# Will this change to a Trainium2 kernel pass its check?

The kernel runs 3 model parts in a row (qwen306, citri, f5) on the 8 cores of one Trainium2 chip. It is written with Tile and Bass and kept as a source tree under src/, which a build step joins into one file. The check builds it, runs it in the instruction-level simulator with the race detector on, and compares the outputs with a reference. The source before the change passes.

## The change

~~~diff
--- a/src/citri/entry.py
+++ b/src/citri/entry.py
@@ -1,8 +1,9 @@
 import concourse.bass as bass
 from src.citri.config import B_XT, HALO, KT, OWN, TAPS, name
-from src.common.exchange import gather
+from src.common.exchange import Exchange
 from src.common.matmul import flip
 from src.common.types import ALU, P
+from src.f5 import mod as f_mod
 def small_moves(k, b):
     wsq, wex = k.sb(f"c.wsq{b}"), k.sb(f"c.wex{b}")
     return [(wsq, wsq[:], k.ins[name("w_sq", b)][:, :].rearrange("(k p) c -> p k c", p=P)), (wex, wex[:], k.ins[name("w_ex", b)][:, :])]
@@ -20,14 +21,18 @@
     nc = k.nc
     nc.vector.tensor_copy(pack[:, :, 0:2], wide[:, :, HALO : 2 * HALO])
     nc.vector.tensor_copy(pack[:, :, 2:4], wide[:, :, OWN : OWN + HALO])
-def enter(k):
+def open_exchange(k):
+    all_edges = k.sb("c.edges")
+    k.nc.gpsimd.memset(all_edges[:], 0.0)
+    return Exchange(k, "edges", [all_edges[:, 1:9].rearrange("p r k e -> p r (k e)"), f_mod.arrivals(k)])
+def enter(k, x):
     nc, xt, y0 = k.nc, k.sb("c.xt"), k.sb("q.y0")
     edge, all_edges = k.sb("c.edge"), k.sb("c.edges")
-    nc.gpsimd.memset(all_edges[:], 0.0)
     ps = flip(k, B_XT, [y0[:OWN, i * P : (i + 1) * P] for i in range(KT)], P, "cxt")
     nc.vector.tensor_copy(xt[:, :, HALO : HALO + OWN], ps[:])
     cut_edges(k, xt, edge)
     flat = all_edges[:].rearrange("p r k e -> p r (k e)")
-    gather(k, flat[:, 1:9, :], edge[:].rearrange("p k e -> p (k e)"), "R p c -> S p R c")
+    x.send(flat[:, 1:9, :], edge[:].rearrange("p k e -> p (k e)"), gather="R p c -> S p R c")
+    x.receive(0)
     edges(k, xt, edge, flat, 0)
 
--- a/src/citri/mlp.py
+++ b/src/citri/mlp.py
@@ -7,11 +7,11 @@
         ps = k.bank(B_HID[half], [P, 6, OWN], F32, "hid")
         for i in range(6):
             m = 6 * half + i
-            w = k.stream.take(f"c.up{b}{m // 4}")
-            accumulate(nc, ps[:, i, :], [(w[:, t, (m % 4) * P : (m % 4 + 1) * P], ht[:, t, :]) for t in range(KT)])
+            col = slice(m * P, (m + 1) * P)
+            accumulate(nc, ps[:, i, :], [(k.stream.take(f"c.up{b}{t // 2}")[:, t % 2, col], ht[:, t, :]) for t in range(KT)])
             nc.scalar.activation(hid[:, m, :], ps[:, i, :], ACT.Gelu_apprx_tanh, bias=k.vec.col(name("b_up", b), m))
-            if m % 4 == 3:
-                k.stream.done(f"c.up{b}{m // 4}")
+    for i in range(3):
+        k.stream.done(f"c.up{b}{i}")
 def down(k, b):
     nc, hid, y, pack = k.nc, k.sb(f"c.hid{b}"), k.sb(f"c.y{b}"), k.sb(f"c.pack{b}")
     ps = k.bank(B_Y, [P, KT, OWN], F32, "y")
--- a/src/citri/out.py
+++ b/src/citri/out.py
@@ -1,9 +1,10 @@
 from src.citri.config import B_XT, KT, WIDTH
-from src.common.exchange import gather
 from src.common.matmul import flip
 from src.common.types import P
-def share(k):
-    gather(k, k.sb("c.y1all")[:].rearrange("p k r t -> p k (r t)"), k.sb("c.out")[:], "R p k t -> S p k (R t)")
+def arrivals(k):
+    return k.sb("c.y1all")[:].rearrange("p k r t -> p k (r t)")
+def share(k, x):
+    x.send(arrivals(k), k.sb("c.out")[:], gather="R p k t -> S p k (R t)")
 def store(k):
     nc, rows = k.nc, k.sb("c.y1rows")
     flat = k.sb("c.y1all")[:].rearrange("p k r t -> p k (r t)")
--- a/src/citri/plan.py
+++ b/src/citri/plan.py
@@ -17,7 +17,7 @@
         p.add(f"c.pool{b}", [P, 8], BF16, s)
     p.add("c.xt", [P, KT, WIDE], BF16, "c_0")
     p.add("c.edge", [P, KT, 4], BF16, "c_0")
-    p.add("c.edges", [P, 10, KT, 4], BF16, "c_0")
+    p.add("c.edges", [P, 10, KT, 4], BF16, "q_proj", "c_0")
     p.add("c.x1", [P, KT, WIDE], F32, "c_0", "c_1")
     p.add("c.x1b", [P, KT, WIDE], BF16, "c_0", "c_1")
     p.add("c.out", [P, KT, OWN], BF16, "c_1", "f_in")
@@ -26,7 +26,7 @@
 def loads():
     out = []
     for b in range(2):
-        out += [Load(f"c.up{b}{i}", name("w_up", b), (0, WIDTH), (512 * i, 512 * i + 512)) for i in range(HIDDEN // 512)]
+        out += [Load(f"c.up{b}{i}", name("w_up", b), (256 * i, 256 * i + 256), (0, HIDDEN)) for i in range(WIDTH // 256)]
         out += [Load(f"c.down{b}{i}", name("w_down", b), (512 * i, 512 * i + 512), (0, WIDTH)) for i in range(HIDDEN // 512)]
     return out
 
--- a/src/citri/squeeze.py
+++ b/src/citri/squeeze.py
@@ -1,13 +1,17 @@
 from src.citri.config import B_SE, HALO, KT, OWN, SQUEEZE, TOKENS, name
 from src.citri.entry import cut_edges, edges
-from src.common.exchange import gather
+from src.common.exchange import Exchange
 from src.common.matmul import accumulate
 from src.common.types import ACT, ALU, AX, F32, P
-def exchange(k, b):
-    nc, y, pack, packs = k.nc, k.sb(f"c.y{b}"), k.sb(f"c.pack{b}"), k.sb(f"c.packs{b}")
-    nc.gpsimd.memset(packs[:], 0.0)
+def open_exchange(k, b):
+    packs = k.sb(f"c.packs{b}")
+    k.nc.gpsimd.memset(packs[:], 0.0)
+    return Exchange(k, f"squeeze{b}", [packs[:, 1:9, :]])
+def exchange(k, b, x):
+    y, pack, packs = k.sb(f"c.y{b}"), k.sb(f"c.pack{b}"), k.sb(f"c.packs{b}")
     cut_edges(k, y, pack[:, KT:].rearrange("p (k e) -> p k e", e=4))
-    gather(k, packs[:, 1:9, :], pack[:], "R p c -> S p R c")
+    x.send(packs[:, 1:9, :], pack[:], gather="R p c -> S p R c")
+    x.close()
     if b == 0:
         edges(k, y, pack, packs, KT)
 def gate(k, b):
--- a/src/common/exchange.py
+++ b/src/common/exchange.py
@@ -1,12 +1,22 @@
 from src.common.types import CORES
 ALL = [list(range(CORES))]
-def gather(k, out, in_, pattern):
-    with k.tc.collective(replica_groups=ALL, shared_outs=[out], sems=1) as cc:
-        inc = cc.remote_dma_broadcast_einops(out, in_, remote_sem=cc.sems[0], repeat=pattern)
-        cc.wait_inc(cc.sems[0], inc, acquire=[out])
-def scatter(k, parts):
-    with k.tc.collective(replica_groups=ALL, shared_outs=[p[0] for p in parts], sems=len(parts)) as cc:
-        incs = [cc.remote_dma_broadcast_einops(o, i, remote_sem=s, rearrange=w) for (o, i, w), s in zip(parts, cc.sems)]
-        for (o, _, _), s, inc in zip(parts, cc.sems, incs):
-            cc.wait_inc(s, inc, acquire=[o])
+class Exchange:
+    def __init__(self, k, name, outs):
+        self.k, self.name, self.outs = k, name, outs
+        self.flow = k.tc.collective(replica_groups=ALL, shared_outs=outs, sems=len(outs))
+        self.handle = self.flow.__enter__()
+        self.due, self.sent = {}, 0
+    def send(self, out, in_, gather=None, scatter=None):
+        i = self.sent
+        word = {"repeat": gather} if gather else {"rearrange": scatter}
+        self.due[i] = (out, self.handle.remote_dma_broadcast_einops(out, in_, remote_sem=self.handle.sems[i], **word))
+        self.sent += 1
+        return i
+    def receive(self, i):
+        out, inc = self.due.pop(i)
+        self.handle.wait_inc(self.handle.sems[i], inc, acquire=[out])
+    def close(self):
+        for i in sorted(self.due):
+            self.receive(i)
+        self.flow.__exit__(None, None, None)
 
--- /dev/null
+++ b/src/common/warm.py
@@ -0,0 +1,12 @@
+from src.common.types import BF16, F32, P
+WIDE = 512
+def plan(p, first, last):
+    p.add("warm", [P, WIDE], BF16, first, last)
+def start(k):
+    k.nc.vector.memset(k.sb("warm")[:], 0.0)
+def hold(k, bank, count, after=None):
+    w = k.sb("warm")
+    ps = k.bank(bank, [P, WIDE], F32, "warm")
+    for _ in range(count):
+        k.nc.tensor.matmul(ps[:], lhsT=w[:, :P], rhs=w[:], start=True, stop=True)
+
--- a/src/f5/attn.py
+++ b/src/f5/attn.py
@@ -1,5 +1,5 @@
 from src.common import softmax
-from src.common.exchange import scatter
+from src.common.exchange import Exchange
 from src.common.matmul import accumulate, flip
 from src.common.types import ALU, F32, P
 from src.f5.config import B_PT, B_PV, B_S, HEAD, HEADS, OWN, SCALE, TILES, TOKENS
@@ -17,12 +17,15 @@
     softmax.divide(nc.gpsimd, p[:, h, :], cell(N_INV))
     turned = flip(k, B_PT, [p[:, h, i * P : (i + 1) * P] for i in range(TILES)], P, "fpt")
     nc.vector.tensor_copy(k.sb("f.pt")[:, h, :, j * P : (j + 1) * P], turned[:])
-def mix(k):
+def open_exchange(k):
+    return Exchange(k, "fmix", [k.sb("f.mixall")[:]])
+def mix(k, x):
     nc, qkv, pt, out = k.nc, k.sb("f.qkv"), k.sb("f.pt"), k.sb("f.mix")
     ps = k.bank(B_PV, [P, TOKENS], F32, "fpv")
     for h in range(HEADS):
         part = slice(HEAD * h, HEAD * h + HEAD)
         accumulate(nc, ps[part, :], [(qkv[:, i, 256 + HEAD * h : 256 + HEAD * h + HEAD], pt[:, h, i, :]) for i in range(TILES)])
     nc.vector.tensor_copy(out[:], ps[:])
-    scatter(k, [(k.sb("f.mixall")[:], out[:], "R p (S t) -> S p R t")])
+    x.send(k.sb("f.mixall")[:], out[:], scatter="R p (S t) -> S p R t")
+    x.close()
 
--- a/src/f5/entry.py
+++ b/src/f5/entry.py
@@ -1,12 +1,16 @@
-from src.common.exchange import gather
+from src.common.exchange import Exchange
 from src.common.norms import centred
 from src.common.types import ALU
 from src.f5.config import B_SUM, EPS, KT, ORDER, TOKENS, WIDTH
+from src.citri import out as c_out
 from src.f5.mod import vector
-def norm(k):
+def open_exchange(k):
+    return Exchange(k, "z", [k.sb("f.zall")[:], c_out.arrivals(k)])
+def norm(k, x):
     y = k.sb("c.out")
     centred(k, B_SUM, y[:], y[:], ORDER, WIDTH, EPS, k.sb("f.c")[:], k.sb("f.sq")[:], k.sb("f.work")[:], k.sb("f.z")[:])
-    gather(k, k.sb("f.zall")[:], k.sb("f.z")[:], "R p k t -> S p k (R t)")
+    x.send(k.sb("f.zall")[:], k.sb("f.z")[:], gather="R p k t -> S p k (R t)")
+    x.receive(0)
 def shift(k):
     z, h, scale, move = k.sb("f.zall"), k.sb("f.h"), vector(k, 1), vector(k, 0)
     for t in range(KT):
--- a/src/f5/ffn.py
+++ b/src/f5/ffn.py
@@ -9,11 +9,11 @@
         ps = k.bank(B_UP[half], [P, 8, OWN], F32, "fup")
         for i in range(8):
             m = 8 * half + i
-            w = k.stream.take(f"f.up{m // 4}")
-            accumulate(nc, ps[:, i, :], [(w[:, t, (m % 4) * P : (m % 4 + 1) * P], h[:, t, :]) for t in range(KT)])
+            col = slice(m * P, (m + 1) * P)
+            accumulate(nc, ps[:, i, :], [(k.stream.take(f"f.up{t // 2}")[:, t % 2, col], h[:, t, :]) for t in range(KT)])
             nc.scalar.activation(hid[:, m, :], ps[:, i, :], ACT.Gelu_apprx_tanh, bias=k.vec.col("f5_b_up", m))
-            if m % 4 == 3:
-                k.stream.done(f"f.up{m // 4}")
+    for i in range(4):
+        k.stream.done(f"f.up{i}")
 def down(k):
     nc, hid, y = k.nc, k.sb("f.hid"), k.sb("f.y")
     ps = k.bank(B_FF, [P, KT, OWN], F32, "ff")
--- a/src/f5/mod.py
+++ b/src/f5/mod.py
@@ -1,4 +1,3 @@
-from src.common.exchange import gather
 from src.common.matmul import accumulate
 from src.common.types import ACT, ALU, F32, P
 from src.f5.config import B_MOD, KT
@@ -6,7 +5,9 @@
     trig, bias = k.sb("f.trig"), k.sb("f.bias")
     out = [(trig, trig[:, i, :, :], k.ins[f"f5_{n}"][:, :].rearrange("(j p) c -> p j c", p=P)) for i, n in ((0, "cos"), (1, "sin"))]
     return out + [(bias, bias[:, 128 * i : 128 * i + 128], k.ins[f"f5_{n}"][:].unsqueeze(0)) for i, n in enumerate(("b_q", "b_k", "b_v"))]
-def modulate(k):
+def arrivals(k):
+    return k.sb("f.mods")[:].rearrange("p (r c) -> p r c", c=6)
+def modulate(k, x):
     nc, s, half, mod, mods = k.nc, k.sb("f.cond16"), k.sb("f.cond"), k.sb("f.mod"), k.sb("f.mods")
     cond = k.vec.col("f5_cond", 0, KT)
     nc.scalar.activation(half[:], cond, ACT.Tanh, scale=0.5)
@@ -14,12 +15,13 @@
     nc.vector.tensor_tensor(s[:], half[:], cond, ALU.mult)
     ps = k.bank(B_MOD, [P, 6], F32, "mod")
     for c in range(6):
-        w = k.stream.take(f"f.mod{c // 3}")
-        accumulate(nc, ps[:, c : c + 1], [(w[:, t, (c % 3) * P : (c % 3 + 1) * P], s[:, t : t + 1]) for t in range(KT)])
+        col = slice(c * P, (c + 1) * P)
+        accumulate(nc, ps[:, c : c + 1], [(k.stream.take(f"f.mod{t // 4}")[:, t % 4, col], s[:, t : t + 1]) for t in range(KT)])
     for i in range(2):
         k.stream.done(f"f.mod{i}")
     nc.vector.tensor_tensor(mod[:], ps[:], k.vec.col("f5_b_mod", 0, 6), ALU.add)
-    gather(k, mods[:].rearrange("p (r c) -> p r c", c=6), mod[:], "R p c -> S p R c")
+    x.send(arrivals(k), mod[:], gather="R p c -> S p R c")
+    x.close()
     for i in (1, 4):
         nc.vector.tensor_scalar(mods[:, 8 * i : 8 * i + 8], mods[:, 8 * i : 8 * i + 8], 1.0, None, ALU.add)
 def vector(k, i):
--- a/src/f5/out.py
+++ b/src/f5/out.py
@@ -1,11 +1,14 @@
-from src.common.exchange import gather
+from src.common.exchange import Exchange
 from src.common.matmul import flip
 from src.common.types import P
 from src.f5.config import B_OUT, KT, OWN
-def store(k):
+def open_exchange(k):
+    return Exchange(k, "y2", [k.sb("f.rowsall")[:]])
+def store(k, x):
     nc, y, rows, every = k.nc, k.sb("f.y2"), k.sb("f.rows"), k.sb("f.rowsall")
     ps = flip(k, B_OUT, [y[:, t, :] for t in range(KT)], OWN, "y2")
     nc.vector.tensor_copy(rows[:], ps[:].rearrange("p k c -> p (k c)"))
-    gather(k, every[:], rows[:], "R p f -> S p R f")
+    x.send(every[:], rows[:], gather="R p f -> S p R f")
+    x.close()
     nc.sync.dma_start(k.outs[2].rearrange("(r p) f -> p r f", p=OWN), every[:])
 
--- a/src/f5/plan.py
+++ b/src/f5/plan.py
@@ -1,13 +1,13 @@
 from src.common.stream import Load
 from src.common.types import BF16, F32, P
-from src.f5.config import HEADS, HT, KIN, KT, OWN, TILES, TOKENS, WIDTH
+from src.f5.config import HEADS, HIDDEN, HT, KIN, KT, OWN, TILES, TOKENS, WIDTH
 def buffers(p):
     p.add("f.trig", [P, 3, TILES, 32], BF16, "q_boot", "f_attn")
     p.add("f.bias", [1, 384], BF16, "q_boot", "f_attn")
     p.add("f.cond", [P, KT], F32, "q_ffn", "f_in")
     p.add("f.cond16", [P, KT], BF16, "q_ffn", "f_in")
     p.add("f.mod", [P, 6], F32, "q_ffn", "f_in")
-    p.add("f.mods", [P, 48], F32, "q_ffn", "f_ffn")
+    p.add("f.mods", [P, 48], F32, "q_proj", "f_ffn")
     p.add("f.c", [P, KIN, 80], F32, "c_1", "f_in")
     p.add("f.sq", [P, KIN, 80], BF16, "c_1", "f_in")
     p.add("f.work", [P, 80], F32, "c_1", "f_in")
@@ -34,13 +34,13 @@
     p.add("f.y", [P, KT, OWN], F32, "f_ffn")
     p.add("f.y2", [P, KT, OWN], BF16, "f_ffn", "f_out")
     p.add("f.rows", [OWN, WIDTH], BF16, "f_out")
-    p.add("f.rowsall", [OWN, 8, WIDTH], BF16, "f_out")
+    p.add("f.rowsall", [OWN, 8, WIDTH], BF16, "f_proj", "f_out")
 def mod_loads():
-    return [Load(f"f.mod{i}", "f5_w_mod", (0, WIDTH), (384 * i, 384 * i + 384)) for i in range(2)]
+    return [Load(f"f.mod{i}", "f5_w_mod", (512 * i, 512 * i + 512), (0, 768)) for i in range(2)]
 def loads():
     out = [Load(f"f.w{w}", f"f5_w_{w}", (0, WIDTH), (0, 128)) for w in "qkv"]
-    out += [Load(f"f.wo{i}", "f5_w_o", (0, WIDTH), (512 * i, 512 * i + 512)) for i in range(2)]
-    out += [Load(f"f.up{i}", "f5_w_up", (0, WIDTH), (512 * i, 512 * i + 512)) for i in range(4)]
+    out += [Load(f"f.wo{i}", "f5_w_o", (512 * i, 512 * i + 512), (0, WIDTH)) for i in range(2)]
+    out += [Load(f"f.up{i}", "f5_w_up", (256 * i, 256 * i + 256), (0, HIDDEN)) for i in range(4)]
     out += [Load(f"f.down{i}", "f5_w_down", (512 * i, 512 * i + 512), (0, WIDTH)) for i in range(4)]
     return out
 
--- a/src/f5/proj.py
+++ b/src/f5/proj.py
@@ -20,8 +20,8 @@
     nc, every, x1 = k.nc, k.sb("f.mixall"), k.sb("f.x1")
     ps = k.bank(B_ATT, [P, KT, OWN], F32, "att")
     for t in range(KT):
-        w = k.stream.take(f"f.wo{t // 4}")
-        accumulate(nc, ps[:, t, :], [(w[:, r, (t % 4) * P : (t % 4 + 1) * P], every[:, r, :]) for r in range(8)])
+        col = slice(t * P, (t + 1) * P)
+        accumulate(nc, ps[:, t, :], [(k.stream.take(f"f.wo{r // 4}")[:, r % 4, col], every[:, r, :]) for r in range(8)])
     for i in range(2):
         k.stream.done(f"f.wo{i}")
     gated(k, x1[:], ps[:], k.vec.col("f5_b_o", 0, KT), vector(k, 2), k.sb("f.x")[:])
--- a/src/qwen306/boot.py
+++ b/src/qwen306/boot.py
@@ -5,19 +5,20 @@
 def load_inputs(k):
     x, w = k.ins["qwen306_x"], k.sb("q.wqkv")
     tile = lambda j: (k.sb("q.x", j), k.sb("q.x", j)[:], x[j * P : (j + 1) * P, :])
-    burst(k, "x0", [tile(0)])
+    for j in range(2):
+        burst(k, f"x{j}", [tile(j)])
     cols = (("q", 0, 256), ("k", 256, 384), ("v", 384, 512))
     burst(k, "wqkv", [(w, w[:, :, lo:hi], k.ins[f"qwen306_w_{n}"][:, :].rearrange("(k p) c -> p k c", p=P)) for n, lo, hi in cols])
     trig, gain = k.sb("q.trig"), k.sb("q.gain")
     moves = [(trig, trig[:, i, :, :], k.ins[f"qwen306_{n}"][:, :].rearrange("(j p) c -> p j c", p=P)) for i, n in ((0, "cos"), (1, "sin"))]
     moves += [(gain, gain[:, i, :], k.ins[f"qwen306_{n}"][:].partition_broadcast(P)) for i, n in ((0, "g_qn"), (1, "g_kn"))]
-    burst(k, "tables", moves)
-    for j in range(1, TILES):
+    burst(k, "tables", moves, k.nc.scalar)
+    for j in range(2, TILES):
         burst(k, f"x{j}", [tile(j)])
 def load_own(k, pid):
     nc, x, own = k.nc, k.ins["qwen306_x"], k.sb("q.own")
-    nc.scalar.dma_start(own[:LEN_B, :], x[bass.ds(pid * LEN_B + FIRST_B, LEN_B), :])
-    nc.scalar.dma_start(own[LEN_B:, :], x[bass.ds(pid * LEN_A, LEN_A), :])
+    nc.sync.dma_start(own[:LEN_B, :], x[bass.ds(pid * LEN_B + FIRST_B, LEN_B), :])
+    nc.sync.dma_start(own[LEN_B:, :], x[bass.ds(pid * LEN_A, LEN_A), :])
 def make_tables(k):
     nc, trig, gain, turn = k.nc, k.sb("q.trig"), k.sb("q.gain"), k.sb("q.turn")
     nc.scalar.activation(trig[:, 2, :, :], trig[:, 1, :, :], ACT.Copy, scale=-1.0)
--- a/src/qwen306/ffn.py
+++ b/src/qwen306/ffn.py
@@ -5,9 +5,11 @@
     nc, h = k.nc, k.sb("q.h2t")
     act, hid = k.sb("q.act", j % 2), k.sb("q.hid", j % 2)
     gate, up = k.bank(B_GATE[j % 2], [P, 512], F32, "gate"), k.bank(B_UP[j % 2], [P, 512], F32, "up")
-    for ps, w in ((gate, f"q.gate{j}"), (up, f"q.up{j}")):
-        accumulate(nc, ps[:], [(h[:, i, :], k.stream.take(w)[:, i, :]) for i in range(KT)])
-        k.stream.done(w)
+    col = slice(512 * (j % 2), 512 * (j % 2) + 512)
+    for ps, w in ((gate, f"q.gate{j // 2}"), (up, f"q.up{j // 2}")):
+        accumulate(nc, ps[:], [(h[:, i, :], k.stream.take(f"{w}{i // 4}")[:, i % 4, col]) for i in range(KT)])
+        for half in range(2 * (j % 2)):
+            k.stream.done(f"{w}{half}")
     nc.scalar.activation(act[:], gate[:], ACT.Silu)
     nc.vector.tensor_tensor(hid[:], act[:], up[:], ALU.mult)
     ps = flip(k, B_HID[j % 2], [hid[:, i * P : (i + 1) * P] for i in range(4)], P, "hidt")
--- a/src/qwen306/out.py
+++ b/src/qwen306/out.py
@@ -1,8 +1,10 @@
-from src.common.exchange import gather
+from src.common.exchange import Exchange
 from src.qwen306.config import FIRST_B, LEN_A, LEN_B
 def store(k):
     every, out = k.sb("q.y0all"), k.outs[0]
-    gather(k, every[:], k.sb("q.y0")[:], "R p f -> S p R f")
+    x = Exchange(k, "y0", [every[:]])
+    x.send(every[:], k.sb("q.y0")[:], gather="R p f -> S p R f")
+    x.close()
     k.nc.sync.dma_start(out[FIRST_B:, :].rearrange("(r p) f -> p r f", p=LEN_B), every[:LEN_B])
     k.nc.sync.dma_start(out[:FIRST_B, :].rearrange("(r p) f -> p r f", p=LEN_A), every[LEN_B:])
 
--- a/src/qwen306/pipeline.py
+++ b/src/qwen306/pipeline.py
@@ -1,5 +1,5 @@
 from src.common.types import ENG
-from src.qwen306 import attn, qkv
+from src.qwen306 import attn, proj, qkv
 from src.qwen306.config import B_EARLY, B_QKV, B_XT, HEADS, TILES
 def prologue(k):
     for j in range(TILES):
@@ -29,9 +29,13 @@
         attn.turn_mix(k, j - 1)
 def run(k):
     k.turn_st = 0
+    x = proj.open_exchange(k)
     prologue(k)
     with k.tc.manual_schedule(engines={ENG.PE, ENG.Activation, ENG.DVE}):
         for j in range(TILES):
             step(k, j)
+            if j == 3:
+                proj.send_early(k, x)
         attn.turn_mix(k, TILES - 1)
+    proj.send_late(k, x)
 
--- a/src/qwen306/plan.py
+++ b/src/qwen306/plan.py
@@ -32,9 +32,9 @@
     p.add("q.y0all", [P, 8, WIDTH], BF16, "q_ffn", "c_1")
 def loads():
     out = [Load(f"q.wo{i}", "qwen306_w_o", (512 * i, 512 * i + 512), (0, WIDTH)) for i in range(4)]
-    for j in range(6):
+    for j in range(3):
         for w in ("gate", "up"):
-            out.append(Load(f"q.{w}{j}", f"qwen306_w_{w}", (0, WIDTH), (512 * j, 512 * j + 512)))
+            out += [Load(f"q.{w}{j}{half}", f"qwen306_w_{w}", (512 * half, 512 * half + 512), (1024 * j, 1024 * j + 1024)) for half in range(2)]
     out += [Load(f"q.down{i}", "qwen306_w_down", (512 * i, 512 * i + 512), (0, WIDTH)) for i in range(6)]
     return out
 
--- a/src/qwen306/proj.py
+++ b/src/qwen306/proj.py
@@ -1,12 +1,17 @@
-from src.common.exchange import scatter
+from src.common.exchange import Exchange
 from src.common.matmul import accumulate, flip
 from src.common.norms import inv_sqrt, mean_square
 from src.common.types import ALU, F32, P
 from src.qwen306.config import B_H2, B_PROJ, EPS, FIRST_B, KT, LEN_B, WIDTH
-def exchange(k):
-    mix, every = k.sb("q.mix"), k.sb("q.mixall")
-    word = "R p h (S t) -> S p (R h) t"
-    scatter(k, [(every[:, :, :LEN_B], mix[:, :, FIRST_B:], word), (every[:, :, LEN_B:], mix[:, :, :FIRST_B], word)])
+WORD = "R p h (S t) -> S p (R h) t"
+def open_exchange(k):
+    every = k.sb("q.mixall")
+    return Exchange(k, "mix", [every[:, :, LEN_B:], every[:, :, :LEN_B]])
+def send_early(k, x):
+    x.send(k.sb("q.mixall")[:, :, LEN_B:], k.sb("q.mix")[:, :, :FIRST_B], scatter=WORD)
+def send_late(k, x):
+    x.send(k.sb("q.mixall")[:, :, :LEN_B], k.sb("q.mix")[:, :, FIRST_B:], scatter=WORD)
+    x.close()
 def project(k):
     nc, every, x1 = k.nc, k.sb("q.mixall"), k.sb("q.x1")
     ps = k.bank(B_PROJ, [P, WIDTH], F32, "wo")
--- a/src/schedule.py
+++ b/src/schedule.py
@@ -5,7 +5,7 @@
 from src.citri import out as c_out
 from src.citri import plan as c_plan
 from src.citri import squeeze as c_squeeze
-from src.common import consts, stream, vectors
+from src.common import consts, stream, vectors, warm
 from src.common.arena import Arena, Plan
 from src.common.ctx import Ctx
 from src.f5 import attn as f_attn
@@ -41,6 +41,7 @@
     consts.plan(p, first, last)
     vectors.plan(p, sheets, first, last)
     stream.plan(p, first, last)
+    warm.plan(p, first, last)
     q_plan.buffers(p)
     c_plan.buffers(p)
     f_plan.buffers(p)
@@ -54,22 +55,22 @@
         k.vec = vectors.Vectors(k, sheets)
         k.stream = stream.Stream(k, q_plan.loads() + f_plan.mod_loads() + c_plan.loads() + f_plan.loads())
         boot(k, sheets)
-        qwen(k)
-        citri(k)
-        f5(k)
+        f5(k, citri(k, qwen(k)))
 def boot(k, sheets):
-    k.pid_act, k.pid_vector = k.nc.scalar.partition_id(), k.nc.vector.partition_id()
+    k.pid_vector = k.nc.vector.partition_id()
     q_boot.load_inputs(k)
+    warm.start(k)
+    warm.hold(k, q_config.B_TURN, 10)
     k.consts = consts.Consts(k)
     for s in sheets:
         k.vec.clear(s)
     stream.burst(k, "one", k.vec.moves(sheets[0]))
-    q_boot.load_own(k, k.pid_act)
     k.stream.fill(4)
     stream.burst(k, "two", k.vec.moves(sheets[1]))
     k.stream.fill(4)
     stream.burst(k, "small", c_entry.small_moves(k, 0) + c_entry.small_moves(k, 1) + f_mod.small_moves(k))
     k.stream.fill(stream.SLOTS - 8)
+    q_boot.load_own(k, k.nc.sync.partition_id())
     k.vec.turn(sheets[0], q_config.B_TURN)
     q_boot.fold_gain(k)
     q_boot.make_tables(k)
@@ -77,44 +78,52 @@
         k.nc.gpsimd.memset(k.sb("q.qkv", j)[:, 512:513], 1.0)
 def qwen(k):
     q_pipeline.run(k)
-    q_proj.exchange(k)
+    x = c_entry.open_exchange(k)
     q_proj.project(k)
     q_proj.norm(k)
     for j in range(6):
         q_ffn.block(k, j)
     q_ffn.down(k)
-def citri(k):
+    return x
+def citri(k, x):
     k.vec.turn(k.sheets[1], c_config.B_SE)
     f_qkv.make_tables(k)
     for b in range(2):
         c_entry.make_taps(k, b)
-    c_entry.enter(k)
-    f_mod.modulate(k)
+    c_entry.enter(k, x)
+    f_mod.modulate(k, x)
     for b in range(2):
+        x = c_squeeze.open_exchange(k, b)
         halves = c_conv.convolve(k, b, k.sb("c.x1b" if b else "c.xt"))
         c_conv.norm(k, b, halves)
         c_mlp.up(k, b)
         c_mlp.down(k, b)
-        c_squeeze.exchange(k, b)
+        c_squeeze.exchange(k, b, x)
+        if b == 1:
+            x = f_entry.open_exchange(k)
         c_squeeze.residual(k, b, c_squeeze.gate(k, b))
         if b == 0:
             q_out.store(k)
-def f5(k):
-    f_entry.norm(k)
-    c_out.share(k)
+    return x
+def f5(k, x):
+    f_entry.norm(k, x)
+    c_out.share(k, x)
     f_entry.shift(k)
     for j in range(f_config.TILES):
         f_qkv.project(k, j)
         f_qkv.rope(k, j)
+    x.close()
+    x = f_attn.open_exchange(k)
     f_proj.take_own(k)
     for j in range(f_config.TILES):
         for h in range(f_config.HEADS):
             f_attn.weigh(k, j, h)
-    f_attn.mix(k)
+    f_attn.mix(k, x)
+    x = f_out.open_exchange(k)
     c_out.store(k)
     f_proj.project(k)
     f_proj.norm(k)
     f_ffn.up(k)
     f_ffn.down(k)
-    f_out.store(k)
+    f_out.store(k, x)
 
~~~

## Review

The diff opens collectives earlier and widens the lifetimes of c.edges, f.mods and f.rowsall through Plan entries. The import line of src/schedule.py names src/common/arena.py. How does the arena place tiles, and what does it do with first and last phases?

~~~text
$ cat -n src/common/arena.py | sed -n '1,80p'
1	from src.common.types import BANK, P, row_bytes
2	ALIGN = 32
3	SBUF_LIMIT = 207 * 1024
4	class Buffer:
5	    def __init__(self, name, shape, dtype, first, last, copies):
6	        self.name, self.shape, self.dtype = name, list(shape), dtype
7	        self.first, self.last, self.copies = first, last, copies
8	        self.each = -(-row_bytes(shape, dtype) // ALIGN) * ALIGN
9	        self.offset = None
10	    @property
11	    def total(self):
12	        return self.each * self.copies
13	class Plan:
14	    def __init__(self, stages):
15	        self.stages = {s: i for i, s in enumerate(stages)}
16	        self.buffers = {}
17	    def add(self, name, shape, dtype, first, last=None, copies=1):
18	        assert name not in self.buffers, name
19	        a, b = self.stages[first], self.stages[last or first]
20	        assert a <= b, (name, first, last)
21	        self.buffers[name] = Buffer(name, shape, dtype, a, b, copies)
22	    def pack(self):
23	        items = list(self.buffers.values())
24	        span = lambda b: b.last - b.first
25	        orders = [
26	            lambda b: (-span(b), b.first, -b.total),
27	            lambda b: (-b.total, b.first),
28	            lambda b: (-b.total * (span(b) + 1), b.first),
29	            lambda b: (b.first, -span(b), -b.total),
30	        ]
31	        best = min((self.fit(sorted(items, key=o)) for o in orders), key=lambda m: m[0])
32	        assert best[0] <= SBUF_LIMIT, f"{best[0]} bytes of a partition; live at once: {self.floor()}"
33	        for b in items:
34	            b.offset = best[1][b.name]
35	        return best[0]
36	    def fit(self, items):
37	        at, placed = {}, []
38	        for b in items:
39	            live = sorted((at[o.name], at[o.name] + o.total) for o in placed if o.first <= b.last and b.first <= o.last)
40	            pos = 0
41	            for lo, hi in live:
42	                if pos + b.total <= lo:
43	                    break
44	                pos = max(pos, hi)
45	            at[b.name] = pos
46	            placed.append(b)
47	        return max(at[b.name] + b.total for b in items), at
48	    def floor(self):
49	        return {s: sum(b.total for b in self.buffers.values() if b.first <= i <= b.last) for s, i in self.stages.items()}
50	class Arena:
51	    def __init__(self, plan, sbuf, psum):
52	        self.plan, self.sbuf, self.psum = plan, sbuf, psum
53	        self.live, self.count = {}, 0
54	    def tile(self, name, copy=0):
55	        if (name, copy) not in self.live:
56	            self.live[name, copy] = self.fresh(name, copy)
57	        return self.live[name, copy]
58	    def fresh(self, name, copy=0, shape=None, dtype=None):
59	        b = self.plan.buffers[name]
60	        self.count += 1
61	        shape, dtype = list(shape or b.shape), dtype or b.dtype
62	        assert row_bytes(shape, dtype) <= b.each, name
63	        label = f"{name}_{copy}_{self.count}".replace(".", "_")
64	        return self.sbuf.tile(shape, dtype, name=label, tag=label, offset=b.offset + (copy % b.copies) * b.each)
65	    def bank(self, first, shape, dtype, name):
66	        self.count += 1
67	        label = f"{name}_{self.count}".replace(".", "_")
68	        assert first * BANK + row_bytes(shape, dtype) <= 8 * BANK and shape[0] <= P, label
69	        return self.psum.tile(list(shape), dtype, name=label, tag=label, offset=first * BANK)
~~~

The arena gives two buffers disjoint offsets when their stage intervals overlap; otherwise they may share bytes (lines 36-47). SBUF limit is 207 KiB. Hazards so far: a collective's output opened before its planned stage, a collective opened while another is open, tile slots held too long. What is the stage list and the order in src/schedule.py?

~~~text
$ cat -n src/schedule.py | sed -n '22,101p'
22	from src.qwen306 import ffn as q_ffn
23	from src.qwen306 import out as q_out
24	from src.qwen306 import pipeline as q_pipeline
25	from src.qwen306 import plan as q_plan
26	from src.qwen306 import proj as q_proj
27	STAGES = ("q_boot", "q_attn", "q_proj", "q_ffn", "c_0", "c_1", "f_in", "f_attn", "f_proj", "f_ffn", "f_out")
28	def make_sheets():
29	    one, two = vectors.Sheet("one", "q_boot"), vectors.Sheet("two", "c_0")
30	    for v, n in q_config.VECTORS:
31	        one.add(v, n)
32	    for b, sheet in enumerate((one, two)):
33	        for what, n in c_config.VECTORS:
34	            sheet.add(c_config.name(what, b), n)
35	    for v, n in f_config.VECTORS:
36	        two.add(v, n)
37	    return [one, two]
38	def make_plan(sheets):
39	    p = Plan(STAGES)
40	    first, last = STAGES[0], STAGES[-1]
41	    consts.plan(p, first, last)
42	    vectors.plan(p, sheets, first, last)
43	    stream.plan(p, first, last)
44	    q_plan.buffers(p)
45	    c_plan.buffers(p)
46	    f_plan.buffers(p)
47	    p.pack()
48	    return p
49	def run(tc, ins, outs):
50	    k = Ctx(tc, ins, outs)
51	    k.sheets = sheets = make_sheets()
52	    with tc.sbuf_pool(name="arena", bufs=1) as sbuf, tc.psum_pool(name="banks", bufs=1) as psum:
53	        k.arena = Arena(make_plan(sheets), sbuf, psum)
54	        k.vec = vectors.Vectors(k, sheets)
55	        k.stream = stream.Stream(k, q_plan.loads() + f_plan.mod_loads() + c_plan.loads() + f_plan.loads())
56	        boot(k, sheets)
57	        qwen(k)
58	        citri(k)
59	        f5(k)
60	def boot(k, sheets):
61	    k.pid_act, k.pid_vector = k.nc.scalar.partition_id(), k.nc.vector.partition_id()
62	    q_boot.load_inputs(k)
63	    k.consts = consts.Consts(k)
64	    for s in sheets:
65	        k.vec.clear(s)
66	    stream.burst(k, "one", k.vec.moves(sheets[0]))
67	    q_boot.load_own(k, k.pid_act)
68	    k.stream.fill(4)
69	    stream.burst(k, "two", k.vec.moves(sheets[1]))
70	    k.stream.fill(4)
71	    stream.burst(k, "small", c_entry.small_moves(k, 0) + c_entry.small_moves(k, 1) + f_mod.small_moves(k))
72	    k.stream.fill(stream.SLOTS - 8)
73	    k.vec.turn(sheets[0], q_config.B_TURN)
74	    q_boot.fold_gain(k)
75	    q_boot.make_tables(k)
76	    for j in range(q_config.TILES):
77	        k.nc.gpsimd.memset(k.sb("q.qkv", j)[:, 512:513], 1.0)
78	def qwen(k):
79	    q_pipeline.run(k)
80	    q_proj.exchange(k)
81	    q_proj.project(k)
82	    q_proj.norm(k)
83	    for j in range(6):
84	        q_ffn.block(k, j)
85	    q_ffn.down(k)
86	def citri(k):
87	    k.vec.turn(k.sheets[1], c_config.B_SE)
88	    f_qkv.make_tables(k)
89	    for b in range(2):
90	        c_entry.make_taps(k, b)
91	    c_entry.enter(k)
92	    f_mod.modulate(k)
93	    for b in range(2):
94	        halves = c_conv.convolve(k, b, k.sb("c.x1b" if b else "c.xt"))
95	        c_conv.norm(k, b, halves)
96	        c_mlp.up(k, b)
97	        c_mlp.down(k, b)
98	        c_squeeze.exchange(k, b)
99	        c_squeeze.residual(k, b, c_squeeze.gate(k, b))
100	        if b == 0:
101	            q_out.store(k)
~~~

The diff moves lifetimes in three Plan entries while src/common/arena.py lines 36-47 decide sharing from the intervals. Which first and last stages does each buffer of src/ have, so that tiles that an early open may overlay can be listed?

~~~text
$ grep -rnE 'p\.add\(' src
src/citri/plan.py:7:        p.add(f"c.diag{b}", [P, TAPS * KT, P], BF16, "q_ffn", s)
src/citri/plan.py:8:        p.add(f"c.wsq{b}", [P, KT, SQUEEZE], BF16, "q_boot", s)
src/citri/plan.py:9:        p.add(f"c.wex{b}", [SQUEEZE, WIDTH], BF16, "q_boot", s)
src/citri/plan.py:10:        p.add(f"c.z{b}", [OWN, WIDTH], BF16, s)
src/citri/plan.py:11:        p.add(f"c.stat{b}", [P, 32], F32, s)
src/citri/plan.py:12:        p.add(f"c.ht{b}", [P, KT, OWN], BF16, s)
src/citri/plan.py:13:        p.add(f"c.hid{b}", [P, HT, OWN], BF16, s)
src/citri/plan.py:14:        p.add(f"c.y{b}", [P, KT, WIDE], F32, s)
src/citri/plan.py:15:        p.add(f"c.pack{b}", [P, 30], F32, s)
src/citri/plan.py:16:        p.add(f"c.packs{b}", [P, 10, 30], F32, s)
src/citri/plan.py:17:        p.add(f"c.pool{b}", [P, 8], BF16, s)
src/citri/plan.py:18:    p.add("c.xt", [P, KT, WIDE], BF16, "c_0")
src/citri/plan.py:19:    p.add("c.edge", [P, KT, 4], BF16, "c_0")
src/citri/plan.py:20:    p.add("c.edges", [P, 10, KT, 4], BF16, "c_0")
src/citri/plan.py:21:    p.add("c.x1", [P, KT, WIDE], F32, "c_0", "c_1")
src/citri/plan.py:22:    p.add("c.x1b", [P, KT, WIDE], BF16, "c_0", "c_1")
src/citri/plan.py:23:    p.add("c.out", [P, KT, OWN], BF16, "c_1", "f_in")
src/citri/plan.py:24:    p.add("c.y1all", [P, KT, 8, OWN], BF16, "c_1", "f_attn")
src/citri/plan.py:25:    p.add("c.y1rows", [P, 5, WIDTH], BF16, "f_in", "f_attn")
src/qwen306/plan.py:6:    p.add("q.x", [P, WIDTH], BF16, a, z, copies=TILES)
src/qwen306/plan.py:7:    p.add("q.xt", [P, KT, P], BF16, a, z, copies=TILES)
src/qwen306/plan.py:8:    p.add("q.wqkv", [P, KT, 512], BF16, a, z)
src/qwen306/plan.py:9:    p.add("q.trig", [P, 3, TILES, 64], BF16, a)
src/qwen306/plan.py:10:    p.add("q.gain", [P, 2, HEAD], BF16, a)
src/qwen306/plan.py:11:    p.add("q.turn", [P, 2, TILES, 384], BF16, a, z)
src/qwen306/plan.py:12:    p.add("q.stat", [P, 16], F32, a, z, copies=TILES)
src/qwen306/plan.py:13:    p.add("q.waste", [P, WIDTH], BF16, a, "q_proj")
src/qwen306/plan.py:14:    p.add("q.qkv", [P, 528], BF16, a, z, copies=TILES)
src/qwen306/plan.py:15:    p.add("q.rope", [P, 2, 384], BF16, a, z, copies=2)
src/qwen306/plan.py:16:    p.add("q.roped", [P, 384], BF16, a, z, copies=2)
src/qwen306/plan.py:17:    p.add("q.qkt", [P, 3, TOKENS], BF16, b, z)
src/qwen306/plan.py:18:    p.add("q.diag", [P, HEADS, P], BF16, b, z, copies=2)
src/qwen306/plan.py:19:    p.add("q.pt", [P, TILES, HEADS, P], BF16, b, z, copies=2)
src/qwen306/plan.py:20:    p.add("q.mixrow", [P, HEADS, HEAD], BF16, b, z, copies=2)
src/qwen306/plan.py:21:    p.add("q.mix", [P, HEADS, TOKENS], BF16, b, z)
src/qwen306/plan.py:22:    p.add("q.mixall", [P, 16, P], BF16, b, "q_proj")
src/qwen306/plan.py:23:    p.add("q.own", [P, WIDTH], BF16, a, "q_proj")
src/qwen306/plan.py:24:    p.add("q.x1", [P, WIDTH], F32, "q_proj", "q_ffn")
src/qwen306/plan.py:25:    p.add("q.stat2", [P, 4], F32, "q_proj")
src/qwen306/plan.py:26:    p.add("q.h2", [P, WIDTH], BF16, "q_proj")
(88 lines in all)
~~~

The stage list is read; the c intervals are listed, and those of q as far as q.h2. The diff opens y2 over f.rowsall before c_out.store reads c.y1all, whose last stage is f_attn, so an overlay would be a hazard. What intervals and sizes do the f buffers have?

~~~text
$ cat -n src/f5/plan.py | sed -n '1,48p'
1	from src.common.stream import Load
2	from src.common.types import BF16, F32, P
3	from src.f5.config import HEADS, HT, KIN, KT, OWN, TILES, TOKENS, WIDTH
4	def buffers(p):
5	    p.add("f.trig", [P, 3, TILES, 32], BF16, "q_boot", "f_attn")
6	    p.add("f.bias", [1, 384], BF16, "q_boot", "f_attn")
7	    p.add("f.cond", [P, KT], F32, "q_ffn", "f_in")
8	    p.add("f.cond16", [P, KT], BF16, "q_ffn", "f_in")
9	    p.add("f.mod", [P, 6], F32, "q_ffn", "f_in")
10	    p.add("f.mods", [P, 48], F32, "q_ffn", "f_ffn")
11	    p.add("f.c", [P, KIN, 80], F32, "c_1", "f_in")
12	    p.add("f.sq", [P, KIN, 80], BF16, "c_1", "f_in")
13	    p.add("f.work", [P, 80], F32, "c_1", "f_in")
14	    p.add("f.z", [P, KIN, 80], BF16, "c_1", "f_in")
15	    p.add("f.zall", [P, KIN, 640], BF16, "c_1", "f_attn")
16	    p.add("f.h", [P, KT, TOKENS], BF16, "f_in", "f_attn")
17	    p.add("f.qkv", [P, TILES, 384], BF16, "f_attn")
18	    p.add("f.rope", [P, 3, 256], BF16, "f_attn", copies=2)
19	    p.add("f.qkt", [P, 2, TOKENS], BF16, "f_attn")
20	    p.add("f.stat", [P, TILES, 8], F32, "f_attn")
21	    p.add("f.p", [P, HEADS, TOKENS], BF16, "f_attn", copies=2)
22	    p.add("f.pt", [P, HEADS, TILES, TOKENS], BF16, "f_attn")
23	    p.add("f.mix", [P, TOKENS], BF16, "f_attn")
24	    p.add("f.mixall", [P, 8, OWN], BF16, "f_attn", "f_proj")
25	    p.add("f.x", [P, KT, OWN], F32, "f_attn", "f_proj")
26	    p.add("f.x1", [P, KT, OWN], F32, "f_proj", "f_ffn")
27	    p.add("f.x16", [P, KT, OWN], BF16, "f_proj")
28	    p.add("f.c2", [P, KT, OWN], F32, "f_proj")
29	    p.add("f.sq2", [P, KT, OWN], BF16, "f_proj")
30	    p.add("f.work2", [P, OWN], F32, "f_proj")
31	    p.add("f.z2", [P, KT, OWN], BF16, "f_proj")
32	    p.add("f.h2", [P, KT, OWN], BF16, "f_proj", "f_ffn")
33	    p.add("f.hid", [P, HT, OWN], BF16, "f_ffn")
34	    p.add("f.y", [P, KT, OWN], F32, "f_ffn")
35	    p.add("f.y2", [P, KT, OWN], BF16, "f_ffn", "f_out")
36	    p.add("f.rows", [OWN, WIDTH], BF16, "f_out")
37	    p.add("f.rowsall", [OWN, 8, WIDTH], BF16, "f_out")
38	def mod_loads():
39	    return [Load(f"f.mod{i}", "f5_w_mod", (0, WIDTH), (384 * i, 384 * i + 384)) for i in range(2)]
40	def loads():
41	    out = [Load(f"f.w{w}", f"f5_w_{w}", (0, WIDTH), (0, 128)) for w in "qkv"]
42	    out += [Load(f"f.wo{i}", "f5_w_o", (0, WIDTH), (512 * i, 512 * i + 512)) for i in range(2)]
43	    out += [Load(f"f.up{i}", "f5_w_up", (0, WIDTH), (512 * i, 512 * i + 512)) for i in range(4)]
44	    out += [Load(f"f.down{i}", "f5_w_down", (512 * i, 512 * i + 512), (0, WIDTH)) for i in range(4)]
45	    return out
~~~

On the qwen side, q.mixall is opened before the prologue and c.edges and f.mods open in q_proj. What sizes, stage variables and remaining buffers does the qwen plan have?

~~~text
$ cat -n src/qwen306/plan.py | sed -n '1,42p'
1	from src.common.stream import Load
2	from src.common.types import BF16, F32, P
3	from src.qwen306.config import HEAD, HEADS, KT, TILES, TOKENS, WIDTH
4	def buffers(p):
5	    a, b, z = "q_boot", "q_attn", "q_attn"
6	    p.add("q.x", [P, WIDTH], BF16, a, z, copies=TILES)
7	    p.add("q.xt", [P, KT, P], BF16, a, z, copies=TILES)
8	    p.add("q.wqkv", [P, KT, 512], BF16, a, z)
9	    p.add("q.trig", [P, 3, TILES, 64], BF16, a)
10	    p.add("q.gain", [P, 2, HEAD], BF16, a)
11	    p.add("q.turn", [P, 2, TILES, 384], BF16, a, z)
12	    p.add("q.stat", [P, 16], F32, a, z, copies=TILES)
13	    p.add("q.waste", [P, WIDTH], BF16, a, "q_proj")
14	    p.add("q.qkv", [P, 528], BF16, a, z, copies=TILES)
15	    p.add("q.rope", [P, 2, 384], BF16, a, z, copies=2)
16	    p.add("q.roped", [P, 384], BF16, a, z, copies=2)
17	    p.add("q.qkt", [P, 3, TOKENS], BF16, b, z)
18	    p.add("q.diag", [P, HEADS, P], BF16, b, z, copies=2)
19	    p.add("q.pt", [P, TILES, HEADS, P], BF16, b, z, copies=2)
20	    p.add("q.mixrow", [P, HEADS, HEAD], BF16, b, z, copies=2)
21	    p.add("q.mix", [P, HEADS, TOKENS], BF16, b, z)
22	    p.add("q.mixall", [P, 16, P], BF16, b, "q_proj")
23	    p.add("q.own", [P, WIDTH], BF16, a, "q_proj")
24	    p.add("q.x1", [P, WIDTH], F32, "q_proj", "q_ffn")
25	    p.add("q.stat2", [P, 4], F32, "q_proj")
26	    p.add("q.h2", [P, WIDTH], BF16, "q_proj")
27	    p.add("q.h2t", [P, KT, P], BF16, "q_proj", "q_ffn")
28	    p.add("q.act", [P, 512], BF16, "q_ffn", copies=2)
29	    p.add("q.hid", [P, 512], BF16, "q_ffn", copies=2)
30	    p.add("q.hidt", [P, 24, P], BF16, "q_ffn")
31	    p.add("q.y0", [P, WIDTH], BF16, "q_ffn", "c_0")
32	    p.add("q.y0all", [P, 8, WIDTH], BF16, "q_ffn", "c_1")
33	def loads():
34	    out = [Load(f"q.wo{i}", "qwen306_w_o", (512 * i, 512 * i + 512), (0, WIDTH)) for i in range(4)]
35	    for j in range(6):
36	        for w in ("gate", "up"):
37	            out.append(Load(f"q.{w}{j}", f"qwen306_w_{w}", (0, WIDTH), (512 * j, 512 * j + 512)))
38	    out += [Load(f"q.down{i}", "qwen306_w_down", (512 * i, 512 * i + 512), (0, WIDTH)) for i in range(6)]
39	    return out
~~~

The plans use named constants. What are the values of these constants and the long-lived buffers in src/, apart from the per-kernel plans?

~~~text
$ grep -rnE '^[A-Z][A-Z0-9_, ]* = |^    p\.add.*(first|, last)|^def (burst|plan)|^ +p\.add.*s\.first' src
src/citri/config.py:1:TOKENS, WIDTH, HIDDEN, SQUEEZE, TAPS = 640, 768, 1536, 96, 5
src/citri/config.py:2:OWN, HALO = 80, 2
src/citri/config.py:3:WIDE = OWN + 2 * HALO
src/citri/config.py:4:KT, HT = WIDTH // 128, HIDDEN // 128
src/citri/config.py:5:EPS = 1e-6
src/citri/config.py:6:B_XT, B_U, B_HT, B_HID, B_Y, B_SE = 7, (0, 1), 2, (3, 4), 5, 6
src/citri/config.py:7:VECTORS = [("taps", TAPS * KT), ("g_a", KT), ("b_a", KT), ("b_up", HT), ("b_down", KT), ("b_sq", 1), ("b_ex", KT), ("ls", KT)]
src/schedule.py:27:STAGES = ("q_boot", "q_attn", "q_proj", "q_ffn", "c_0", "c_1", "f_in", "f_attn", "f_proj", "f_ffn", "f_out")
src/qwen306/config.py:1:NAME = "qwen306"
src/qwen306/config.py:2:TOKENS, WIDTH, HIDDEN = 1024, 1024, 3072
src/qwen306/config.py:3:HEADS, HEAD = 2, 128
src/qwen306/config.py:4:TILES, KT = TOKENS // 128, WIDTH // 128
src/qwen306/config.py:5:FIRST_B, LEN_B, LEN_A = 384, 80, 48
src/qwen306/config.py:6:SCALE, EPS = 0.088388348, 1e-6
src/qwen306/config.py:7:COLS = ("core_a", "core_b", "hbm")
src/qwen306/config.py:8:SHARDS = {"qwen306_w_q": (None, COLS), "qwen306_w_k": (None, COLS), "qwen306_w_v": (None, COLS)}
src/qwen306/config.py:9:B_S, B_ST, B_PV, B_QKV, B_TURN = 0, (2, 3, 4), 5, 6, 7
src/qwen306/config.py:10:B_XT, B_EARLY = (2, 3, 4), (6, 0, 1)
src/qwen306/config.py:11:B_PROJ, B_H2, B_GATE, B_UP, B_HID, B_DOWN = 6, 4, (0, 2), (1, 3), (4, 5), 6
src/qwen306/config.py:12:VECTORS = [("qwen306_g_a", 8), ("qwen306_g_m", 8)]
src/qwen306/attn.py:4:N_MAX, N_INV = 8, 10
src/qwen306/qkv.py:5:S_MS, S_R, H_MS, H_R = 0, 1, 2, 5
src/common/arena.py:2:ALIGN = 32
src/common/arena.py:3:SBUF_LIMIT = 207 * 1024
src/common/stream.py:2:SLOT = 8192
src/common/stream.py:3:SLOTS = 12
src/common/stream.py:4:def plan(p, first, last):
src/common/stream.py:5:    p.add("ring", [P, SLOT // 2], BF16, first, last, copies=SLOTS)
src/common/stream.py:35:def burst(k, name, moves, engine=None):
src/common/consts.py:2:FAR = -1.0e30
src/common/consts.py:3:def plan(p, first, last):
src/common/consts.py:4:    p.add("ident", [P, P], BF16, first, last)
src/common/consts.py:5:    p.add("ident32", [P, P], F32, first, last)
src/common/consts.py:6:    p.add("ones", [P, P], BF16, first, last)
src/common/consts.py:7:    p.add("causal", [P, P], BF16, first, last)
src/common/consts.py:8:    p.add("causal_t", [P, 2, P], BF16, first, last)
src/common/consts.py:9:    p.add("minus_half", [P, 128], F32, first, last)
src/common/vectors.py:9:def plan(p, sheets, first, last):
src/common/exchange.py:2:ALL = [list(range(CORES))]
src/common/types.py:2:BF16, F32 = mybir.dt.bfloat16, mybir.dt.float32
(63 lines in all)
~~~

The diff makes the q ffn hold four loads and f.up hold four loads at once, and passes an engine to burst. How does the stream allot slots, in which order may done be called, and what does burst accept?

~~~text
$ cat -n src/common/stream.py | sed -n '1,70p'
1	from src.common.types import BF16, P, row_bytes
2	SLOT = 8192
3	SLOTS = 12
4	def plan(p, first, last):
5	    p.add("ring", [P, SLOT // 2], BF16, first, last, copies=SLOTS)
6	class Load:
7	    def __init__(self, name, source, rows, cols):
8	        self.name, self.source, self.rows, self.cols = name, source, rows, cols
9	        self.shape = [P, (rows[1] - rows[0]) // P, cols[1] - cols[0]]
10	        assert row_bytes(self.shape, BF16) <= SLOT, name
11	    def view(self, ins):
12	        (r0, r1), (c0, c1) = self.rows, self.cols
13	        return ins[self.source][r0:r1, c0:c1].rearrange("(k p) c -> p k c", p=P)
14	class Stream:
15	    def __init__(self, k, loads):
16	        self.k, self.loads, self.next, self.freed = k, loads, 0, 0
17	        self.tiles = {}
18	        self.sems = [k.tc.alloc_semaphore(f"ring{i}") for i in range(SLOTS)]
19	    def fill(self, count):
20	        for _ in range(count):
21	            if self.next < len(self.loads):
22	                n, load = self.next, self.loads[self.next]
23	                slot = n % SLOTS
24	                t = self.k.arena.fresh("ring", slot, load.shape)
25	                with self.k.tc.tile_critical(name=f"load_{load.name}", done={(self.sems[slot], 16): [t]}):
26	                    self.k.nc.sync.dma_start(t[:], load.view(self.k.ins)).then_inc(self.sems[slot], 16)
27	                self.tiles[load.name] = t
28	                self.next += 1
29	    def take(self, name):
30	        return self.tiles[name]
31	    def done(self, name):
32	        assert self.loads[self.freed].name == name, f"{name} is used out of order"
33	        self.freed += 1
34	        self.fill(1)
35	def burst(k, name, moves, engine=None):
36	    sem, tiles = k.tc.alloc_semaphore(f"burst_{name}"), []
37	    for t, _, _ in moves:
38	        if not any(t is u for u in tiles):
39	            tiles.append(t)
40	    with k.tc.tile_critical(name=f"burst_{name}", done={(sem, 16 * len(moves)): tiles}):
41	        for _, dst, src in moves:
42	            (engine or k.nc.sync).dma_start(dst, src).then_inc(sem, 16)
~~~

src/common/stream.py lines 31-34 free ring slots in load order, and the changed done order matches the changed load order; burst line 35 takes an engine. Open: f.rowsall (16384 bytes, from f_proj) against c.y1all and c.y1rows (last f_attn). What are the constants and the vector sheets that enter the packing?

~~~text
$ grep -rnE '^HEAD|^VEC|^TOKENS|^OWN|^KT|^KIN|^TILES|^HEADS|^FIRST_B|^def name|sheets?\b.*(add|width|rows)|add\(f|range\(max|def row_bytes|\.add\(f?"(vec|sheet|row|v\.)|^B_[A-Z]+.*=|, first, last' src
src/citri/config.py:1:TOKENS, WIDTH, HIDDEN, SQUEEZE, TAPS = 640, 768, 1536, 96, 5
src/citri/config.py:2:OWN, HALO = 80, 2
src/citri/config.py:4:KT, HT = WIDTH // 128, HIDDEN // 128
src/citri/config.py:6:B_XT, B_U, B_HT, B_HID, B_Y, B_SE = 7, (0, 1), 2, (3, 4), 5, 6
src/citri/config.py:7:VECTORS = [("taps", TAPS * KT), ("g_a", KT), ("b_a", KT), ("b_up", HT), ("b_down", KT), ("b_sq", 1), ("b_ex", KT), ("ls", KT)]
src/citri/config.py:8:def name(what, b):
src/citri/plan.py:7:        p.add(f"c.diag{b}", [P, TAPS * KT, P], BF16, "q_ffn", s)
src/citri/plan.py:8:        p.add(f"c.wsq{b}", [P, KT, SQUEEZE], BF16, "q_boot", s)
src/citri/plan.py:9:        p.add(f"c.wex{b}", [SQUEEZE, WIDTH], BF16, "q_boot", s)
src/citri/plan.py:10:        p.add(f"c.z{b}", [OWN, WIDTH], BF16, s)
src/citri/plan.py:11:        p.add(f"c.stat{b}", [P, 32], F32, s)
src/citri/plan.py:12:        p.add(f"c.ht{b}", [P, KT, OWN], BF16, s)
src/citri/plan.py:13:        p.add(f"c.hid{b}", [P, HT, OWN], BF16, s)
src/citri/plan.py:14:        p.add(f"c.y{b}", [P, KT, WIDE], F32, s)
src/citri/plan.py:15:        p.add(f"c.pack{b}", [P, 30], F32, s)
src/citri/plan.py:16:        p.add(f"c.packs{b}", [P, 10, 30], F32, s)
src/citri/plan.py:17:        p.add(f"c.pool{b}", [P, 8], BF16, s)
src/schedule.py:34:            sheet.add(c_config.name(what, b), n)
src/schedule.py:41:    consts.plan(p, first, last)
src/schedule.py:42:    vectors.plan(p, sheets, first, last)
src/schedule.py:43:    stream.plan(p, first, last)
src/qwen306/config.py:2:TOKENS, WIDTH, HIDDEN = 1024, 1024, 3072
src/qwen306/config.py:3:HEADS, HEAD = 2, 128
src/qwen306/config.py:4:TILES, KT = TOKENS // 128, WIDTH // 128
src/qwen306/config.py:5:FIRST_B, LEN_B, LEN_A = 384, 80, 48
src/qwen306/config.py:9:B_S, B_ST, B_PV, B_QKV, B_TURN = 0, (2, 3, 4), 5, 6, 7
src/qwen306/config.py:10:B_XT, B_EARLY = (2, 3, 4), (6, 0, 1)
src/qwen306/config.py:11:B_PROJ, B_H2, B_GATE, B_UP, B_HID, B_DOWN = 6, 4, (0, 2), (1, 3), (4, 5), 6
src/qwen306/config.py:12:VECTORS = [("qwen306_g_a", 8), ("qwen306_g_m", 8)]
src/common/arena.py:5:    def __init__(self, name, shape, dtype, first, last, copies):
src/common/arena.py:17:    def add(self, name, shape, dtype, first, last=None, copies=1):
src/common/arena.py:20:        assert a <= b, (name, first, last)
src/common/stream.py:4:def plan(p, first, last):
src/common/stream.py:5:    p.add("ring", [P, SLOT // 2], BF16, first, last, copies=SLOTS)
src/common/consts.py:3:def plan(p, first, last):
src/common/consts.py:4:    p.add("ident", [P, P], BF16, first, last)
src/common/consts.py:5:    p.add("ident32", [P, P], F32, first, last)
src/common/consts.py:6:    p.add("ones", [P, P], BF16, first, last)
src/common/consts.py:7:    p.add("causal", [P, P], BF16, first, last)
src/common/consts.py:8:    p.add("causal_t", [P, 2, P], BF16, first, last)
(56 lines in all)
~~~

The packing needs the vector buffers, whose plan is in src/common/vectors.py at line 9. Which buffers does each sheet add, with which stages?

~~~text
$ cat -n src/common/vectors.py | sed -n '1,55p'
1	from src.common.types import BF16, F32, P
2	class Sheet:
3	    def __init__(self, name, turned):
4	        self.name, self.turned, self.rows, self.used = name, turned, {}, 0
5	    def add(self, vec, count):
6	        assert self.used + count <= P, (self.name, vec)
7	        self.rows[vec] = (self.used, count)
8	        self.used += count
9	def plan(p, sheets, first, last):
10	    for s in sheets:
11	        p.add(f"vec.{s.name}.rows", [P, P], BF16, first, s.turned)
12	        p.add(f"vec.{s.name}", [P, P], F32, first, last)
13	class Vectors:
14	    def __init__(self, k, sheets):
15	        self.k, self.sheets = k, sheets
16	        self.home = {v: s for s in sheets for v in s.rows}
17	    def clear(self, sheet):
18	        self.k.nc.gpsimd.memset(self.k.sb(f"vec.{sheet.name}.rows")[:], 0.0)
19	    def moves(self, sheet):
20	        rows, out = self.k.sb(f"vec.{sheet.name}.rows"), []
21	        for vec, (at, count) in sheet.rows.items():
22	            src = self.k.ins[vec]
23	            flat = src[:] if len(src.shape) == 1 else src[:, :].flatten()
24	            size = flat.shape[0]
25	            if size < P:
26	                out.append((rows, rows[at : at + 1, :size], flat.unsqueeze(0)))
27	            else:
28	                out.append((rows, rows[at : at + count, :], flat.rearrange("(r c) -> r c", c=P)))
29	        return out
30	    def turn(self, sheet, bank):
31	        k = self.k
32	        ps = k.bank(bank, [P, P], BF16, "vec")
33	        k.nc.tensor.transpose(ps[:], k.sb(f"vec.{sheet.name}.rows")[:], k.consts.ident[:])
34	        k.nc.vector.tensor_copy(k.sb(f"vec.{sheet.name}")[:], ps[:])
35	    def col(self, vec, i=0, n=1, rows=P):
36	        s = self.home[vec]
37	        at, count = s.rows[vec]
38	        assert i + n <= count
39	        return self.k.sb(f"vec.{s.name}")[:rows, at + i : at + i + n]
~~~

Packing by size (arena line 27) reaches the attention floor, with y1rows and y1all above the 16384 bytes of f.rowsall, so that overlay likely does not arise. Open: what a collective does at entry and exit. Where do the libraries define collective and wait_inc?

~~~text
$ grep -rnE 'def (collective|wait_inc|remote_dma_broadcast_einops|manual_schedule)|class .*Collective|shared_outs' lib/concourse
(library or docs, not printed)
~~~

The grep pointed to lib/concourse/tile.py for the collective context and its wait_inc. What does its contract say about the ready barrier at entry?

~~~text
$ cat -n lib/concourse/tile.py | sed -n '603,682p'
(library or docs, not printed)
~~~

Open: whether columns 0 to 383 of q.mix are written before send_early at j == 3. Where do turn_mix, q.mix, pid_act, c.y1all, the early-opened tiles and HIDDEN appear?

~~~text
$ grep -rnE 'turn_mix|q\.mix"|pid_act|^HEADS|HIDDEN =|mix\[|^from src.common.exchange|c\.y1all|y1rows"|f\.mods"|q\.mixall"|f\.mixall"|gather\(|scatter\(|^TOKENS.*HEAD|NAME = "f5"|^def (step|mix|take_own)' src
src/citri/squeeze.py:3:from src.common.exchange import gather
src/citri/squeeze.py:10:    gather(k, packs[:, 1:9, :], pack[:], "R p c -> S p R c")
src/citri/plan.py:24:    p.add("c.y1all", [P, KT, 8, OWN], BF16, "c_1", "f_attn")
src/citri/plan.py:25:    p.add("c.y1rows", [P, 5, WIDTH], BF16, "f_in", "f_attn")
src/citri/out.py:2:from src.common.exchange import gather
src/citri/out.py:6:    gather(k, k.sb("c.y1all")[:].rearrange("p k r t -> p k (r t)"), k.sb("c.out")[:], "R p k t -> S p k (R t)")
src/citri/out.py:8:    nc, rows = k.nc, k.sb("c.y1rows")
src/citri/out.py:9:    flat = k.sb("c.y1all")[:].rearrange("p k r t -> p k (r t)")
src/citri/entry.py:3:from src.common.exchange import gather
src/citri/entry.py:31:    gather(k, flat[:, 1:9, :], edge[:].rearrange("p k e -> p (k e)"), "R p c -> S p R c")
src/schedule.py:61:    k.pid_act, k.pid_vector = k.nc.scalar.partition_id(), k.nc.vector.partition_id()
src/schedule.py:67:    q_boot.load_own(k, k.pid_act)
src/qwen306/proj.py:1:from src.common.exchange import scatter
src/qwen306/proj.py:7:    mix, every = k.sb("q.mix"), k.sb("q.mixall")
src/qwen306/proj.py:9:    scatter(k, [(every[:, :, :LEN_B], mix[:, :, FIRST_B:], word), (every[:, :, LEN_B:], mix[:, :, :FIRST_B], word)])
src/qwen306/proj.py:11:    nc, every, x1 = k.nc, k.sb("q.mixall"), k.sb("q.x1")
src/qwen306/config.py:2:TOKENS, WIDTH, HIDDEN = 1024, 1024, 3072
src/qwen306/config.py:3:HEADS, HEAD = 2, 128
src/qwen306/attn.py:29:def mix(k, j):
src/qwen306/attn.py:39:def turn_mix(k, j):
src/qwen306/attn.py:44:    nc.vector.tensor_copy(k.sb("q.mix")[:, :, j * P : (j + 1) * P], ps[:])
src/qwen306/plan.py:21:    p.add("q.mix", [P, HEADS, TOKENS], BF16, b, z)
src/qwen306/plan.py:22:    p.add("q.mixall", [P, 16, P], BF16, b, "q_proj")
src/qwen306/out.py:1:from src.common.exchange import gather
src/qwen306/out.py:5:    gather(k, every[:], k.sb("q.y0")[:], "R p f -> S p R f")
src/qwen306/pipeline.py:15:def step(k, j):
src/qwen306/pipeline.py:29:        attn.turn_mix(k, j - 1)
src/qwen306/pipeline.py:36:        attn.turn_mix(k, TILES - 1)
src/common/exchange.py:3:def gather(k, out, in_, pattern):
src/common/exchange.py:7:def scatter(k, parts):
src/f5/proj.py:7:def take_own(k):
src/f5/proj.py:9:    every = k.sb("c.y1all")[:].rearrange("p k r t -> p k (r t)")
src/f5/proj.py:20:    nc, every, x1 = k.nc, k.sb("f.mixall"), k.sb("f.x1")
src/f5/config.py:1:TOKENS, WIDTH, HIDDEN = 512, 1024, 2048
src/f5/config.py:2:HEADS, HEAD, OWN = 2, 64, 64
src/f5/attn.py:2:from src.common.exchange import scatter
src/f5/attn.py:20:def mix(k):
src/f5/attn.py:27:    scatter(k, [(k.sb("f.mixall")[:], out[:], "R p (S t) -> S p R t")])
src/f5/plan.py:10:    p.add("f.mods", [P, 48], F32, "q_ffn", "f_ffn")
src/f5/plan.py:24:    p.add("f.mixall", [P, 8, OWN], BF16, "f_attn", "f_proj")
(48 lines in all)
~~~

The listing shows turn_mix(j) writing columns j*128 to j*128+127 of q.mix (attn.py 44), and step calling turn_mix(j-1), so calls after j == 3 have tiles 0 to 2 written. f5 has 512 tokens. The removed pid_act had its one reader in boot. Question: does the changed kernel pass the check?

## Verdict

1. The change opens collectives before their data exists, sends the first 384 of the 1024 columns of q.mix early, cuts weight loads by rows, and adds warm matmuls.
2. Early send: FIRST_B is 384, three tiles of 128. turn_mix(2) precedes it in program order (pipeline.py 29, attn.py 44). Receives come in close, before project.
3. Main risk: y2 opens over f.rowsall before c_out.store uses c.y1all and c.y1rows, whose last stage is f_attn, so the arena may overlay them. Size order (arena.py 27) reaches the q_attn floor. Above the ring, f.rowsall takes bytes 0 to 16384. f.h and f.pt, 8192 bytes each, take the same range and are finished by mix. c.y1all takes 16384 to 24064 and c.y1rows 24064 to 31744. No overlap.
4. c.edges and f.mods now start in q_proj, where they open. The c.edges memset precedes its ready signal.
5. Semaphores: sends follow the order of sems, and collectives here do not nest.
6. Stream: done order equals load order; at most four loads of 12 slots are held together. Every new load is at most 8192 bytes.
7. Open: warm PSUM use, the sync-queue load_own and the scheduler's treatment of a send inside manual_schedule were not read; all are likely harmless.

Forecast: passes.

## The check

~~~text
tile_stack_qwen306_citri_f5.py: 38 modules, 1148 lines
Relative error of output 0 in the simulator: 3.375e-03
Relative error of output 1 in the simulator: 3.932e-03
Relative error of output 2 in the simulator: 4.742e-03
1 passed
~~~

## What the pass rests on

The changed kernel passed, with relative errors of 3.375e-03, 3.932e-03 and 4.742e-03. The early send is safe only if tile 2 of q.mix is written before it. Where in step does turn_mix(j - 1) stand, and what condition gates send_early in the changed source?

~~~text
$ cat -n src/qwen306/pipeline.py | sed -n '1,42p'
1	from src.common.types import ENG
2	from src.qwen306 import attn, proj, qkv
3	from src.qwen306.config import B_EARLY, B_QKV, B_XT, HEADS, TILES
4	def prologue(k):
5	    for j in range(TILES):
6	        qkv.row_scale(k, j)
7	        qkv.turn_x(k, j, B_XT[j % 3])
8	        if j < 3:
9	            qkv.scale_rows(k, j, qkv.project(k, j, B_EARLY[j]))
10	    for j in range(2):
11	        qkv.rope(k, j)
12	        qkv.turn_qk(k, j)
13	    for h in range(HEADS):
14	        attn.scores(k, 0, h)
15	def step(k, j):
16	    if j + 2 < TILES:
17	        qkv.rope(k, j + 2)
18	    if j + 1 < TILES:
19	        for h in range(HEADS):
20	            attn.scores(k, j + 1, h)
21	    for g in range(0, j + 1, 2):
22	        attn.weigh(k, j, g)
23	    if j + 3 < TILES:
24	        qkv.scale_rows(k, j + 3, qkv.project(k, j + 3, B_QKV))
25	    if j + 2 < TILES:
26	        qkv.turn_qk(k, j + 2)
27	    attn.mix(k, j)
28	    if j:
29	        attn.turn_mix(k, j - 1)
30	def run(k):
31	    k.turn_st = 0
32	    x = proj.open_exchange(k)
33	    prologue(k)
34	    with k.tc.manual_schedule(engines={ENG.PE, ENG.Activation, ENG.DVE}):
35	        for j in range(TILES):
36	            step(k, j)
37	            if j == 3:
38	                proj.send_early(k, x)
39	        attn.turn_mix(k, TILES - 1)
40	    proj.send_late(k, x)
~~~

Line 29 writes tile j - 1 of q.mix at the end of step(j), and lines 37-38 send after step(3), so columns 0 to 383 are written by then. The patch moves the send to after step(2), when turn_mix(1) is the latest and columns 256 to 383 are unwritten. How does the check report a send whose source is not yet complete?

The condition j == 3 in src/qwen306/pipeline.py line 37 places the early send behind turn_mix(2), so that all FIRST_B = 384 columns (three tiles of 128) of q.mix are written before the remote DMA reads them. With j == 2 the columns 256 to 383 are written after the send in program order. The send should read SBUF bytes that its tensor has not written, a bad read.

~~~diff
--- a/src/qwen306/pipeline.py
+++ b/src/qwen306/pipeline.py
@@ -34,7 +34,7 @@
     with k.tc.manual_schedule(engines={ENG.PE, ENG.Activation, ENG.DVE}):
         for j in range(TILES):
             step(k, j)
-            if j == 3:
+            if j == 2:
                 proj.send_early(k, x)
         attn.turn_mix(k, TILES - 1)
     proj.send_late(k, x)
~~~

Bad read: the build should accept the kernel, and the simulator should stop at the early send with a message on uninitialized or potentially conflicting SBUF bytes of q.mix, columns 256 to 383, before any output is compared.

~~~text
tile_stack_qwen306_citri_f5.py: 38 modules, 1148 lines
E   concourse.bass_interp.WorkerFailure: Worker process crashed during simulation: 2 (exit code 1), 3 (exit code 1), 8 (exit code 1)
E   Worker 2 raised RuntimeError: Attempt to read data for sbuf tensor q_mix_0_109_669 (id: 84) accessed memory that's partially uninitialized [len(self.mem_ids) = 192]
E   caused by RuntimeError: in instruction I-733: OpDebugInfo(OpDebugInfoData { op_name: None, tensorizer_id: None, filename: Some("tile_stack_qwen306_citri_f5.py"), lineno: Some(211), bass_funcname: Some("common_exchange__Exchange.send"), kernel_name: Some("test_tile_stack_qwen306_citri_f5:timed_kernel"), 
E   (The other workers' errors are in this exception's `raised`, and on stderr.)
1 failed
~~~

## Why

In src/qwen306/pipeline.py the early send of q.mix columns 0 to 383 follows step(3), whose last call is turn_mix(2). Line 44 of src/qwen306/attn.py writes 128 columns per tile, so tiles 0 to 2 are written ahead of the send in program order, and the kernel passed. With the condition changed to j == 2, turn_mix(2) came after the send, and worker 2 stopped in Exchange.send on a read of q_mix memory that was partially uninitialized. The runs do not isolate the earlier opening of collectives, the placement of f.rowsall, c.edges and f.mods, or the recut weight loads. In these runs the sends of q.mix held where the turn_mix calls that write the sent columns came first in the program, and the early send failed where one of them came after it.

Read before the verdict: src/common/arena.py:1-80, src/schedule.py:22-101, src/f5/plan.py:1-48, src/qwen306/plan.py:1-42, src/common/stream.py:1-70, src/common/vectors.py:1-55, lib/concourse/tile.py:603-682.
